# Will this change to a Trainium2 kernel pass its check?

The kernel runs 3 model parts in a row (gptneo, yuan, nllbd) on the 8 cores of one Trainium2 chip. It is written with Tile and Bass and kept as a source tree under src/, which a build step joins into one file. The check builds it, runs it in the instruction-level simulator with the race detector on, and compares the outputs with a reference. The source before the change passes.

## The change

~~~diff
--- a/src/common/layout.py
+++ b/src/common/layout.py
@@ -19,15 +19,16 @@
     "qk_cos": (114 * K, 2 * K, "qkv", "rope"),
     "qk_sin": (116 * K, 2 * K, "qkv", "rope"),
     "qk_rot": (118 * K, 2 * K, "qkv", "rope"),
-    **{f"k_raw{i}": (152 * K + 8 * K * i, 8 * K, "load", "keys1") for i in range(3)},
-    **{f"k_raw{i}": (56 * K - 8 * K * (i - 3), 8 * K, "keys0", "keys2") for i in range(3, 8)},
+    **{f"k_raw{i}": (152 * K + 8 * K * i, 8 * K, "load", "keys0") for i in range(3)},
+    **{f"k_raw{i}": (56 * K - 8 * K * (i - 3), 8 * K, "keys0", "keys1") for i in (3, 4)},
+    **{f"k_raw{i}": (152 * K + 8 * K * (i - 5), 8 * K, "sum0", "keys2") for i in (5, 6, 7)},
     **{f"k_t{i}": (64 * K + 8 * K * i, 8 * K, "keys0" if i < 5 else "keys2", "keys2") for i in range(8)},
     "s_t": (112 * K, 1 * K, "probs", "probs"),
     "p": (113 * K, 1 * K, "probs", "probs"),
-    "spread": (160 * K, 4 * K, "keys2", "probs"),
-    "p_blk": (164 * K, 4 * K, "probs", "values"),
-    "zeros": (159 * K, 1 * K, "keys2", "final"),
-    **{f"v_raw{i}": (8 * K * i, 8 * K, "qkv" if i < 3 else "probs", "values") for i in range(8)},
+    "spread": (148 * K, 4 * K, "rope", "probs"),
+    "p_blk": (118 * K, 4 * K, "probs", "values"),
+    "zeros": (205 * K + 512, 1 * K, "load", "final"),
+    **{f"v_raw{i}": (8 * K * i, 8 * K, "qkv", "values") for i in range(8)},
     "w_o": (128 * K, 8 * K, "keys2", "sum1"),
     "mix_t": (125 * K + 512, 512, "values", "part"),
     "yo_part0": (32 * K, 2 * K, "part", "sum1"),
@@ -41,7 +42,7 @@
     "mem_t": (118 * K, 6 * K, "memory", "ln2"),
     "kc_t": (124 * K, 768, "cross", "cross"),
     "vc": (124 * K + 768, 768, "cross", "crossmix"),
-    "rows3": (152 * K, 6 * K, "keys2", "final"),
+    "rows3": (152 * K, 6 * K, "probs", "final"),
     "xn3": (0, 2 * K, "self", "mlp"),
     "h3": (2 * K, 2 * K, "self", "mlp"),
     "q3_t": (4 * K, 256, "self", "cross"),
@@ -57,13 +58,13 @@
     "res_b": (16 * K, 2 * K, "mlp", "mlp"),
     "x_blk": (203 * K, 512, "load", "sum0"),
     "y0_blk": (203 * K + 512, 512, "sum0", "qkv"),
-    "y0_own": (203 * K, 512, "qkv", "selfmix"),
+    "y0_own": (203 * K, 512, "qkv", "crossmix"),
     "y1_blk0": (204 * K, 256, "sum1", "sum1"),
-    "y1_blk1": (204 * K + 256, 256, "sum1", "self"),
-    "v_new": (205 * K + 512, 1 * K, "qkv", "probs"),
+    "y1_blk1": (204 * K + 256, 256, "sum1", "crossmix"),
+    "v_new": (206 * K + 512, 1 * K, "qkv", "probs"),
     "q_bf": (123 * K, 512, "qkv", "rope"),
     "q_t": (204 * K + 512, 512, "qkv", "keys2"),
-    "pv_new": (124 * K, 512, "probs", "values"),
+    "pv_new": (122 * K, 512, "probs", "values"),
     "dot_junk": (123 * K + 512, 512, "qkv", "rope"),
     "stat": (205 * K, 256, "load", "final"),
     "rx_gptneo_parts": (176 * K, 4 * K, "load", "final"),
@@ -92,8 +93,8 @@
     "vec_rows1": (122 * K + 512, 256, "load", "load"),
     "gains_b": (122 * K + 768, 96, "load", "load"),
     "trig_b": (123 * K, 256, "load", "load"),
-    "vec_rows3": (158 * K, 256, "keys2", "probs"),
-    "gains3_b": (158 * K + 256, 96, "keys2", "probs"),
+    "vec_rows3": (158 * K, 256, "probs", "probs"),
+    "gains3_b": (158 * K + 256, 96, "probs", "probs"),
 }
 BANKS = {
     "vec_t1": (2, 1, "load", "load"),
@@ -136,28 +137,28 @@
     "s3_1": (0, 1, "selfmix", "selfmix"),
     "p3_t": (1, 1, "selfmix", "selfmix"),
     "mix3": (2, 1, "selfmix", "selfmix"),
-    "y1b": (3, 1, "selfmix", "selfmix"),
+    "y1b": (4, 1, "crossmix", "crossmix"),
     "c_t0": (0, 1, "cross", "cross"),
     "c_t1": (1, 1, "cross", "cross"),
     "cq": (3, 1, "cross", "cross"),
     "cs_0": (0, 1, "crossmix", "crossmix"),
-    "cs_1": (4, 1, "cross", "crossmix"),
+    "cs_1": (1, 1, "crossmix", "crossmix"),
     "cp_t": (5, 1, "crossmix", "crossmix"),
     "cmix": (3, 1, "crossmix", "crossmix"),
-    "m_t0": (1, 1, "mlp", "mlp"),
+    "m_t0": (0, 1, "mlp", "mlp"),
     "m_t1": (2, 1, "mlp", "mlp"),
     "hid3_0": (3, 1, "mlp", "mlp"),
     "hid3_1": (4, 1, "mlp", "mlp"),
     "part3_0": (5, 1, "mlp", "mlp"),
-    "part3_1": (0, 1, "mlp", "mlp"),
+    "part3_1": (1, 1, "mlp", "mlp"),
     "blk3": (1, 1, "final", "final"),
+    "warm_qkv": (1, 1, "keys1", "keys1"),
     "warm_v": (1, 1, "values", "values"),
     "warm_part": (1, 1, "part", "part"),
     "warm_ln1": (5, 1, "ln1", "ln1"),
     "warm_soft": (4, 1, "selfmix", "selfmix"),
     "warm_mix": (5, 1, "selfmix", "selfmix"),
     "warm_csoft": (2, 1, "crossmix", "crossmix"),
-    "warm_cmix": (1, 1, "crossmix", "crossmix"),
     "warm_ln3": (3, 1, "ln3", "ln3"),
     "warm_last": (2, 1, "final", "final"),
 }
--- a/src/nllbd/weights.py
+++ b/src/nllbd/weights.py
@@ -22,13 +22,12 @@
     _attention(env, "w_q", "w_k", "w_v")
 def second(env, arrived):
     env.stream.hold(arrived)
-    env.w_o3 = _full(env, "w_o", "w_o3")
     env.mem = env.sbuf("mem", [P, RT, D])
     env.stream.load(env.mem, env.ins["nllbd_mem"][:, :].rearrange("(r p) d -> p r d", p=P))
-    _attention(env, "w_cq")
+    env.w_o3 = _full(env, "w_o", "w_o3")
+    _attention(env, "w_ck", "w_cv", "w_cq")
 def third(env, arrived):
     env.stream.hold(arrived)
-    _attention(env, "w_ck", "w_cv")
     env.w_co3 = _full(env, "w_co", "w_co3")
     env.w_up3 = env.sbuf("w_up3", [P, KT, HID])
     env.stream.load(env.w_up3, _rows(env, "w_up"))
--- a/src/schedule.py
+++ b/src/schedule.py
@@ -15,39 +15,37 @@
         qkv.loads(env)
         consts.own_columns(env, k)
         consts.build(env, k)
+        prepare(env, k)
         h = prologue.norm(env, k)
         k.vecs1.finish(k)
         consts.trig(env, k)
         hid = up.run(env, k, h)
         part = down.run(env, hid)
-        for c in range(3, 8):
+        for c in (3, 4):
             cache.load(c)
         parts = combine.send(env, xch, part)
         for c in range(3):
             cache.turn(c)
+        for c in (5, 6, 7):
+            cache.load(c)
         y0 = combine.total(env, k, xch, parts)
-        cache.turn(3)
+        for c in (3, 4, 5):
+            cache.turn(c)
+        for c in range(6):
+            vals.load(c)
+        warm(env, k, "warm_qkv", 8)
         q = qkv.run(env, k, y0)
-        for c in range(3):
-            vals.load(c)
         outproj.own_columns(env, y0)
         probs.prepare(env, k)
-        prepare(env, k)
-        cache.turn(4)
+        outproj.loads(env)
+        for c in (6, 7):
+            vals.load(c)
+            cache.turn(c)
+        env.stream.store(env.outs[0][:, :], y0[:].rearrange("p r f -> p (r f)"))
+        s_t = scores.begin(env)
+        for c in range(8):
+            scores.chunk(env, q, cache, s_t, c)
         nllbd_weights.small(env, k)
-        s_t = scores.begin(env)
-        for c in range(4):
-            scores.chunk(env, q, cache, s_t, c)
-        for c in range(5, 8):
-            cache.turn(c)
-            scores.chunk(env, q, cache, s_t, c - 1)
-        scores.chunk(env, q, cache, s_t, 7)
-        for c in range(3, 6):
-            vals.load(c)
-        outproj.loads(env)
-        for c in range(6, 8):
-            vals.load(c)
-        env.stream.store(env.outs[0][:, :], y0[:].rearrange("p r f -> p (r f)"))
         p = probs.run(env, k, q, s_t)
         k.gains3.finish()
         k.vecs3.finish(k)
@@ -55,25 +53,25 @@
         mix = vals.run(p)
         sent0 = outproj.partial(env, xch, mix, 0)
         part1 = outproj.partial_sums(env, mix, 1)
-        warm(env, k, "warm_part", 8)
+        warm(env, k, "warm_part", 12)
         y1 = outproj.total(env, k, xch, sent0, 0)
         sent1 = outproj.send(xch, part1, 1)
         nllbd_weights.second(env, y1)
-        warm(env, k, "warm_ln1", 26)
+        warm(env, k, "warm_ln1", 22)
         res, heads = selfattn.run(env, k, xch, y1)
         mem = memory.turn(env, k)
+        warm(env, k, "warm_mix", 6)
         nllbd_weights.third(env, heads)
-        y1b = outproj.total(env, k, xch, sent1, 1)
-        warm(env, k, "warm_mix", 4)
         selfattn.finish(env, k, res, heads)
         memory.keys_values(env, k, mem)
         heads = cross.run(env, k, xch, res, mem)
+        y1b = outproj.total(env, k, xch, sent1, 1)
         for i, y in enumerate((y1, y1b)):
             env.stream.store(env.outs[1][:, i * 1024 : (i + 1) * 1024], y[:].rearrange("p r f -> p (r f)"))
-        warm(env, k, "warm_cmix", 10)
+        warm(env, k, "warm_csoft", 12)
         cross.finish(env, k, res, heads)
         warm(env, k, "warm_ln3", 9)
         part = mlp.run(env, k, res)
-        warm(env, k, "warm_last", 10)
+        warm(env, k, "warm_last", 13)
         final.run(env, k, xch, part)
 
--- a/src/yuan/values.py
+++ b/src/yuan/values.py
@@ -25,7 +25,7 @@
                         mix[:, i, :, :].rearrange("p a h -> p (a h)"), self.raw[c][:, i % CHUNK, u, :],
                         p.blk[:, u, i, :], start=False, stop=u == U - 1, skip_group_check=True,
                     )
-            if c > 2:
+            if 2 < c < CHUNKS - 1:
                 warm(self.env, self.k, "warm_v", 5)
         mix_t = self.env.sbuf("mix_t", [P, HEADS, P])
         nc.vector.tensor_copy(out=mix_t[:], in_=by_head)
~~~

## Review

The diff moves many byte ranges and banks in src/common/layout.py, among them k_raw5 to k_raw7, spread, zeros, pv_new and p_blk. Which offsets, sizes and first and last phases do the neighbouring entries of the table hold, and how does the head of the file define them?

~~~text
$ cat -n src/common/layout.py | sed -n '1,80p'
1	K = 1024
2	STAGES = (
3	    "load", "norm", "up", "down", "keys0", "sum0", "keys1", "qkv", "rope", "keys2", "probs", "values", "part", "sum1",
4	    "ln1", "self", "selfmix", "memory", "ln2", "cross", "crossmix", "ln3", "mlp", "final",
5	)
6	BUFFERS = {
7	    **{f"g_up{i}": (8 * K * i, 8 * K, "load", "up") for i in range(4)},
8	    **{f"g_down{i}": (32 * K + 8 * K * i, 8 * K, "load", "down") for i in range(4)},
9	    "x0": (104 * K, 2 * K, "load", "norm"),
10	    "x1": (106 * K, 2 * K, "load", "norm"),
11	    "xn": (108 * K, 4 * K, "norm", "norm"),
12	    "h": (112 * K, 4 * K, "norm", "up"),
13	    "hid": (116 * K, 2 * K, "up", "down"),
14	    "part": (118 * K, 4 * K, "down", "sum0"),
15	    **{f"w_{n}": (128 * K + 8 * K * i, 8 * K, "load", "qkv") for i, n in enumerate("qkv")},
16	    "y0_t": (104 * K, 4 * K, "qkv", "qkv"),
17	    "sq_junk": (108 * K, 4 * K, "qkv", "qkv"),
18	    "qk_s": (112 * K, 2 * K, "qkv", "rope"),
19	    "qk_cos": (114 * K, 2 * K, "qkv", "rope"),
20	    "qk_sin": (116 * K, 2 * K, "qkv", "rope"),
21	    "qk_rot": (118 * K, 2 * K, "qkv", "rope"),
22	    **{f"k_raw{i}": (152 * K + 8 * K * i, 8 * K, "load", "keys1") for i in range(3)},
23	    **{f"k_raw{i}": (56 * K - 8 * K * (i - 3), 8 * K, "keys0", "keys2") for i in range(3, 8)},
24	    **{f"k_t{i}": (64 * K + 8 * K * i, 8 * K, "keys0" if i < 5 else "keys2", "keys2") for i in range(8)},
25	    "s_t": (112 * K, 1 * K, "probs", "probs"),
26	    "p": (113 * K, 1 * K, "probs", "probs"),
27	    "spread": (160 * K, 4 * K, "keys2", "probs"),
28	    "p_blk": (164 * K, 4 * K, "probs", "values"),
29	    "zeros": (159 * K, 1 * K, "keys2", "final"),
30	    **{f"v_raw{i}": (8 * K * i, 8 * K, "qkv" if i < 3 else "probs", "values") for i in range(8)},
31	    "w_o": (128 * K, 8 * K, "keys2", "sum1"),
32	    "mix_t": (125 * K + 512, 512, "values", "part"),
33	    "yo_part0": (32 * K, 2 * K, "part", "sum1"),
34	    "yo_part1": (34 * K, 2 * K, "part", "sum1"),
35	    "w_o3": (64 * K, 16 * K, "part", "selfmix"),
36	    "w_co3": (80 * K, 16 * K, "part", "crossmix"),
37	    "w_up3": (96 * K, 8 * K, "part", "mlp"),
38	    "w_down3": (104 * K, 8 * K, "part", "mlp"),
39	    **{f"w_att3_{i}": (136 * K + 2 * K * i, 2 * K, "values", "cross") for i in range(6)},
40	    "mem": (112 * K, 6 * K, "sum1", "memory"),
41	    "mem_t": (118 * K, 6 * K, "memory", "ln2"),
42	    "kc_t": (124 * K, 768, "cross", "cross"),
43	    "vc": (124 * K + 768, 768, "cross", "crossmix"),
44	    "rows3": (152 * K, 6 * K, "keys2", "final"),
45	    "xn3": (0, 2 * K, "self", "mlp"),
46	    "h3": (2 * K, 2 * K, "self", "mlp"),
47	    "q3_t": (4 * K, 256, "self", "cross"),
48	    "k3_t": (4 * K + 256, 256, "self", "self"),
49	    "v3": (4 * K + 512, 256, "self", "selfmix"),
50	    "mix3": (4 * K + 768, 256, "selfmix", "crossmix"),
51	    "p3": (5 * K, 3 * K, "self", "crossmix"),
52	    "pn3": (8 * K, 1536, "self", "crossmix"),
53	    "pt3": (10 * K, 1536, "selfmix", "crossmix"),
54	    "hid3": (12 * K, 1 * K, "mlp", "mlp"),
55	    "part3": (13 * K, 2 * K, "mlp", "final"),
56	    "blk3": (15 * K, 256, "final", "final"),
57	    "res_b": (16 * K, 2 * K, "mlp", "mlp"),
58	    "x_blk": (203 * K, 512, "load", "sum0"),
59	    "y0_blk": (203 * K + 512, 512, "sum0", "qkv"),
60	    "y0_own": (203 * K, 512, "qkv", "selfmix"),
61	    "y1_blk0": (204 * K, 256, "sum1", "sum1"),
62	    "y1_blk1": (204 * K + 256, 256, "sum1", "self"),
63	    "v_new": (205 * K + 512, 1 * K, "qkv", "probs"),
64	    "q_bf": (123 * K, 512, "qkv", "rope"),
65	    "q_t": (204 * K + 512, 512, "qkv", "keys2"),
66	    "pv_new": (124 * K, 512, "probs", "values"),
67	    "dot_junk": (123 * K + 512, 512, "qkv", "rope"),
68	    "stat": (205 * K, 256, "load", "final"),
69	    "rx_gptneo_parts": (176 * K, 4 * K, "load", "final"),
70	    "rx_gptneo_y": (180 * K, 4 * K, "load", "final"),
71	    "rx_yuan_parts0": (184 * K, 2 * K, "load", "final"),
72	    "rx_yuan_y0": (186 * K, 2 * K, "load", "final"),
73	    "rx_yuan_parts1": (188 * K, 2 * K, "load", "final"),
74	    "rx_yuan_y1": (190 * K, 2 * K, "load", "final"),
75	    "rx_nllbd_self": (192 * K, 2 * K, "load", "final"),
76	    "rx_nllbd_cross": (194 * K, 2 * K, "load", "final"),
77	    "rx_nllbd_parts": (196 * K, 2 * K, "load", "final"),
78	    "rx_nllbd_y": (198 * K, 2 * K, "load", "final"),
79	    "ident": (200 * K, 256, "load", "final"),
80	    "ident_f": (200 * K + 256, 512, "load", "final"),
~~~

Those lines give stages and byte ranges: line 24 starts k_t5 at 104 K in keys2, while y0_t (line 16) and sq_junk (line 17) hold 104 K to 112 K in qkv, and the diff turns chunk 5 before qkv.run. What do the remaining table lines hold near zeros, v_new and the banks moved?

~~~text
$ cat -n src/common/layout.py | sed -n '80,159p'
80	    "ident_f": (200 * K + 256, 512, "load", "final"),
81	    "ident_8": (200 * K + 768, 256, "load", "final"),
82	    "ones": (201 * K, 256, "load", "final"),
83	    "ones_8": (201 * K + 256, 256, "load", "final"),
84	    "causal": (201 * K + 512, 256, "load", "final"),
85	    "place": (201 * K + 768, 32, "load", "probs"),
86	    "vecs1": (201 * K + 800, 32, "load", "up"),
87	    "vecs3": (201 * K + 832, 64, "load", "final"),
88	    "gains": (202 * K, 192, "load", "final"),
89	    "gains3": (202 * K + 192, 192, "load", "final"),
90	    "trig": (202 * K + 384, 512, "load", "rope"),
91	    "row_down": (122 * K, 512, "load", "sum0"),
92	    "vec_rows1": (122 * K + 512, 256, "load", "load"),
93	    "gains_b": (122 * K + 768, 96, "load", "load"),
94	    "trig_b": (123 * K, 256, "load", "load"),
95	    "vec_rows3": (158 * K, 256, "keys2", "probs"),
96	    "gains3_b": (158 * K + 256, 96, "keys2", "probs"),
97	}
98	BANKS = {
99	    "vec_t1": (2, 1, "load", "load"),
100	    "trig_t": (3, 1, "load", "load"),
101	    "vec_t3": (4, 1, "probs", "probs"),
102	    "x_t0": (0, 1, "norm", "norm"),
103	    "x_t1": (1, 1, "norm", "norm"),
104	    "up0": (2, 1, "up", "up"),
105	    "up1": (3, 1, "up", "up"),
106	    **{f"down{i}": (4 + i, 1, "down", "down") for i in range(4)},
107	    **{f"k_t{i}": (4 + i, 1, "keys0", "keys2") for i in range(4)},
108	    "y0": (0, 1, "sum0", "sum0"),
109	    "h_t0": (0, 1, "qkv", "qkv"),
110	    "h_t1": (1, 1, "qkv", "qkv"),
111	    "qk": (2, 1, "qkv", "qkv"),
112	    "v": (3, 1, "qkv", "qkv"),
113	    "q_t": (0, 1, "rope", "rope"),
114	    "s_t": (0, 1, "keys2", "probs"),
115	    "s": (1, 1, "probs", "probs"),
116	    **{f"p_t{i}": ((2, 5, 6, 7)[i], 1, "probs", "probs") for i in range(4)},
117	    "mix": (3, 1, "values", "part"),
118	    "yo0": (4, 1, "part", "part"),
119	    "yo1": (5, 1, "part", "part"),
120	    "yo2": (6, 1, "part", "part"),
121	    "yo3": (7, 1, "part", "part"),
122	    "mem_t0": (0, 1, "memory", "memory"),
123	    "mem_t1": (1, 1, "memory", "memory"),
124	    "mem_t2": (4, 1, "memory", "memory"),
125	    "kc": (5, 1, "ln2", "cross"),
126	    "vc": (2, 1, "ln2", "cross"),
127	    "y1": (3, 1, "sum1", "sum1"),
128	    "res0": (6, 1, "self", "mlp"),
129	    "res1": (7, 1, "self", "mlp"),
130	    "x3_t0": (0, 1, "self", "self"),
131	    "x3_t1": (1, 1, "self", "self"),
132	    "q3": (2, 1, "self", "self"),
133	    "k3": (3, 1, "self", "self"),
134	    "v3": (4, 1, "self", "self"),
135	    "s3_0": (5, 1, "self", "self"),
136	    "s3_1": (0, 1, "selfmix", "selfmix"),
137	    "p3_t": (1, 1, "selfmix", "selfmix"),
138	    "mix3": (2, 1, "selfmix", "selfmix"),
139	    "y1b": (3, 1, "selfmix", "selfmix"),
140	    "c_t0": (0, 1, "cross", "cross"),
141	    "c_t1": (1, 1, "cross", "cross"),
142	    "cq": (3, 1, "cross", "cross"),
143	    "cs_0": (0, 1, "crossmix", "crossmix"),
144	    "cs_1": (4, 1, "cross", "crossmix"),
145	    "cp_t": (5, 1, "crossmix", "crossmix"),
146	    "cmix": (3, 1, "crossmix", "crossmix"),
147	    "m_t0": (1, 1, "mlp", "mlp"),
148	    "m_t1": (2, 1, "mlp", "mlp"),
149	    "hid3_0": (3, 1, "mlp", "mlp"),
150	    "hid3_1": (4, 1, "mlp", "mlp"),
151	    "part3_0": (5, 1, "mlp", "mlp"),
152	    "part3_1": (0, 1, "mlp", "mlp"),
153	    "blk3": (1, 1, "final", "final"),
154	    "warm_v": (1, 1, "values", "values"),
155	    "warm_part": (1, 1, "part", "part"),
156	    "warm_ln1": (5, 1, "ln1", "ln1"),
157	    "warm_soft": (4, 1, "selfmix", "selfmix"),
158	    "warm_mix": (5, 1, "selfmix", "selfmix"),
159	    "warm_csoft": (2, 1, "crossmix", "crossmix"),
~~~

The diff rewrites first and last stages in src/common/layout.py, and line 24 still names keys2 as the first stage of k_t5. Which lines of src/ use BUFFERS, STAGES or BANKS, and where are k_t and k_raw tiles requested?

~~~text
$ grep -rnE 'BUFFERS|STAGES|BANKS|k_t|k_raw|def sbuf|def psum|\.free\(|release' src
src/nllbd/selfattn.py:13:    k_t = env.sbuf("k3_t", [P, P])
src/nllbd/selfattn.py:14:    nc.scalar.activation(out=k_t[:], in_=kk[:], func=ACT.Identity, bias=k.vecs3["nllbd_b_k"])
src/nllbd/selfattn.py:20:    s = attend.scores(env, k, ("s3_0", "s3_1"), q_t, k_t, k.causal[:])
src/nllbd/cross.py:8:    s = attend.scores(env, k, ("cs_0", "cs_1"), q_t, mem.k_t)
src/nllbd/memory.py:28:    mem.k_t = env.sbuf("kc_t", [P, MEM])
src/nllbd/memory.py:29:    scale_shift(env, 1, mem.k_t[:], mem.kc[:], None, k.vecs3["nllbd_b_ck"])
src/nllbd/attend.py:22:def scores(env, k, banks, q_t, k_t, mask=None):
src/nllbd/attend.py:23:    nc, n, out = env.nc, k_t.shape[1], []
src/nllbd/attend.py:29:        nc.tensor.matmul(s[:], q_t[rows, :], k_t[rows, :], start=mask is None, stop=True)
src/common/arena.py:1:from src.common.layout import BANKS, BUFFERS, STAGES
src/common/arena.py:5:    order = {s: i for i, s in enumerate(STAGES)}
src/common/arena.py:6:    rows = [("sbuf", n, *r) for n, r in BUFFERS.items()] + [("psum", n, *r) for n, r in BANKS.items()]
src/common/arena.py:18:    def sbuf(self, name, shape, dtype):
src/common/arena.py:19:        at, size = BUFFERS[name][:2]
src/common/arena.py:25:    def psum(self, name, shape, dtype):
src/common/arena.py:26:        bank = BANKS[name][0]
src/common/layout.py:2:STAGES = (
src/common/layout.py:6:BUFFERS = {
src/common/layout.py:22:    **{f"k_raw{i}": (152 * K + 8 * K * i, 8 * K, "load", "keys1") for i in range(3)},
src/common/layout.py:23:    **{f"k_raw{i}": (56 * K - 8 * K * (i - 3), 8 * K, "keys0", "keys2") for i in range(3, 8)},
src/common/layout.py:24:    **{f"k_t{i}": (64 * K + 8 * K * i, 8 * K, "keys0" if i < 5 else "keys2", "keys2") for i in range(8)},
src/common/layout.py:98:BANKS = {
src/common/layout.py:107:    **{f"k_t{i}": (4 + i, 1, "keys0", "keys2") for i in range(4)},
src/common/env.py:22:    def sbuf(self, name, shape, dtype=BF16):
src/common/env.py:24:    def psum(self, name, shape, dtype=F32):
src/common/exchange.py:2:BUFFERS = {
src/common/exchange.py:20:        self.rx = {n: self.env.sbuf("rx_" + n, s, BF16) for n, s in BUFFERS.items()}
src/yuan/scores.py:10:                s_t[:, head, b : b + 1], keys.k_t[c][:, i, g, :], q.q_t[:, head, b : b + 1], start=True, stop=True
src/yuan/keys.py:11:        self.raw, self.k_t = {}, []
src/yuan/keys.py:13:        raw = self.raw[c] = self.env.sbuf(f"k_raw{c}", [P, CHUNK, U, E])
src/yuan/keys.py:17:        self.k_t.append(self.env.sbuf(f"k_t{c}", [P, CHUNK, G, P]))
src/yuan/keys.py:20:            bank = self.env.psum(f"k_t{turn % 4}", [P, G, U, SUB], BF16)
src/yuan/keys.py:23:            copy(self.env, ENGINES[turn % 8], self.k_t[c][:, i, :, :], bank[:].rearrange("p g u s -> p g (u s)"))
~~~

The grep shows src/common/arena.py line 5 as a user of STAGES and lines 6, 19 and 26 as users of BUFFERS and BANKS, and src/yuan/keys.py line 17 as the request for k_t. Open hazards: k_t5 over y0_t and sq_junk, bank 1 of warm_qkv over h_t1, k_raw5 to 7 over k_raw0 to 2. Does arena.py refuse an overlap, release by order of request, or check nothing while kernel code runs?

~~~text
$ cat -n src/common/arena.py | sed -n '1,60p'
1	from src.common.layout import BANKS, BUFFERS, STAGES
2	BANK = 2048
3	SIZE = {"float32": 4, "bfloat16": 2}
4	def check():
5	    order = {s: i for i, s in enumerate(STAGES)}
6	    rows = [("sbuf", n, *r) for n, r in BUFFERS.items()] + [("psum", n, *r) for n, r in BANKS.items()]
7	    for i, (kind, name, at, size, first, last) in enumerate(rows):
8	        assert order[first] <= order[last], name
9	        for kind2, name2, at2, size2, first2, last2 in rows[:i]:
10	            bytes_meet = kind == kind2 and at < at2 + size2 and at2 < at + size
11	            lives_meet = order[first] <= order[last2] and order[first2] <= order[last]
12	            assert not (bytes_meet and lives_meet), f"{name} and {name2} share {kind} bytes while both live"
13	class Arena:
14	    def __init__(self, tc, stack):
15	        check()
16	        self._sbuf = stack.enter_context(tc.sbuf_pool(name="arena", bufs=1))
17	        self._psum = stack.enter_context(tc.psum_pool(name="banks", bufs=1))
18	    def sbuf(self, name, shape, dtype):
19	        at, size = BUFFERS[name][:2]
20	        need = SIZE[dtype.name] if hasattr(dtype, "name") else 4
21	        for n in shape[1:]:
22	            need *= n
23	        assert need <= size, f"{name} needs {need} bytes, the plan has {size}"
24	        return self._sbuf.tile(list(shape), dtype, name=name, tag=name, offset=at)
25	    def psum(self, name, shape, dtype):
26	        bank = BANKS[name][0]
27	        return self._psum.tile(list(shape), dtype, name=name, tag=name, offset=bank * BANK)
~~~

src/common/arena.py lines 7 to 12 compare the byte ranges and stages of the table, and lines 24 and 27 place tiles at fixed offsets, without a stage test at request; release order is not shown. The diff leaves k_t5 at keys2, so the table test cannot see turn(5) moved ahead of qkv.run. Which tile and offset does turn write, and with which engines?

~~~text
$ cat -n src/yuan/keys.py | sed -n '1,40p'
1	from src.common.env import BF16, P
2	from src.common.turn import copy
3	from src.yuan.config import CHUNK, CHUNKS, E, G, SUB, U
4	ENGINES = (0, 1, 0, 0, 1, 0, 1, 0)
5	def groups_of(cache):
6	    return cache[:, :, :, :].rearrange("b k s e -> (b k s e)").rearrange("(i p x) -> p i x", p=P, x=U * E)
7	class Keys:
8	    def __init__(self, env, k):
9	        self.env, self.k = env, k
10	        self.src = groups_of(env.ins["yuan_k_past"])
11	        self.raw, self.k_t = {}, []
12	    def load(self, c):
13	        raw = self.raw[c] = self.env.sbuf(f"k_raw{c}", [P, CHUNK, U, E])
14	        self.env.stream.load(raw, self.src[:, c * CHUNK : (c + 1) * CHUNK, :], raw[:].rearrange("p i u e -> p i (u e)"))
15	    def turn(self, c):
16	        nc, raw = self.env.nc, self.raw[c]
17	        self.k_t.append(self.env.sbuf(f"k_t{c}", [P, CHUNK, G, P]))
18	        for i in range(CHUNK):
19	            turn = c * CHUNK + i
20	            bank = self.env.psum(f"k_t{turn % 4}", [P, G, U, SUB], BF16)
21	            for u in range(U):
22	                nc.tensor.transpose(bank[:, :, u, :], raw[:, i, u, :], self.k.ident[:])
23	            copy(self.env, ENGINES[turn % 8], self.k_t[c][:, i, :, :], bank[:].rearrange("p g u s -> p g (u s)"))
~~~

src/common/layout.py lines 16 and 17 give y0_t and sq_junk the bytes of k_t5, and the diff calls qkv.run after turn(5). Which instructions of qkv.run request and write those two tiles, and does q depend on them?

~~~text
$ cat -n src/yuan/qkv.py | sed -n '1,60p'
1	from src.common.env import ACT, ALU, BF16, F32, P
2	from src.common.norm import rms_scale
3	from src.common.stream import LONGEST
4	from src.common.turn import turn_columns
5	from src.yuan.config import D, EPS, HEADS, KT, SCALE
6	class Query:
7	    pass
8	def loads(env):
9	    env.w_qkv = []
10	    for n in "qkv":
11	        w = env.sbuf("w_" + n, [P, KT, 256])
12	        env.stream.load(w, env.ins["yuan_w_" + n][:, :].rearrange("(p j) n -> p j n", p=P), longest=LONGEST)
13	        env.w_qkv.append(w)
14	def run(env, k, y0):
15	    nc = env.nc
16	    flat = y0[:].rearrange("p r f -> p (r f)")
17	    junk = env.sbuf("sq_junk", [P, D])
18	    rstd, rstd_q = rms_scale(env, k.stat, junk[:], flat, D, EPS, SCALE)
19	    h = env.sbuf("y0_t", [P, KT, P])
20	    turn_columns(env, k, h, flat, ("h_t0", "h_t1"), k.gains["yuan_g_a"])
21	    qk, v = env.psum("qk", [P, 512]), env.psum("v", [P, 256])
22	    for j in range(KT):
23	        for acc, w in zip((qk[:, 0:256], qk[:, 256:512], v[:]), env.w_qkv):
24	            first = j == 0 and w is not env.w_qkv[1]
25	            nc.tensor.matmul(acc, h[:, j, :], w[:, j, :], start=first, stop=j == KT - 1, skip_group_check=True)
26	    out = Query()
27	    s = env.sbuf("qk_s", [P, 4, 2, 64], F32)
28	    s_flat = s[:].rearrange("p h c e -> p (h c e)")
29	    nc.scalar.activation(out=s_flat[:, 0:256], in_=qk[:, 0:256], func=ACT.Copy, scale=rstd_q)
30	    nc.scalar.activation(out=s_flat[:, 256:512], in_=qk[:, 256:512], func=ACT.Copy, scale=rstd)
31	    out.v = env.sbuf("v_new", [P, HEADS, P], F32)
32	    nc.vector.tensor_scalar(
33	        out=out.v[:].rearrange("p h e -> p (h e)"), in0=v[:], scalar1=rstd, scalar2=None, op0=ALU.mult
34	    )
35	    rot = _turn(env, k, s)
36	    q = env.sbuf("q_bf", [P, HEADS, P])
37	    nc.vector.tensor_copy(out=q[:], in_=rot[:, 0:2, :])
38	    turned = env.psum("q_t", [P, HEADS, P], BF16)
39	    for head in range(HEADS):
40	        nc.tensor.transpose(turned[:, head, :], q[:, head, :], k.ident[:])
41	    out.q_t = env.sbuf("q_t", [P, HEADS, P])
42	    nc.vector.tensor_copy(out=out.q_t[:], in_=turned[:])
43	    out.s_new = k.stat[:, 32:34]
44	    dots = env.sbuf("dot_junk", [P, P], F32)
45	    for head in range(HEADS):
46	        nc.vector.tensor_tensor_reduce(
47	            out=dots[:], in0=rot[:, head, :], in1=rot[:, 2 + head, :], scale=1.0, scalar=0.0, op0=ALU.mult, op1=ALU.add,
48	            accum_out=k.stat[:, 32 + head : 33 + head],
49	        )
50	    return out
51	def _turn(env, k, s):
52	    nc = env.nc
53	    cos, sin = env.sbuf("qk_cos", [P, 4, 2, 64], F32), env.sbuf("qk_sin", [P, 4, 2, 64], F32)
54	    for i, t in enumerate((cos, sin)):
55	        trig = k.trig[:, i, :].unsqueeze(1).to_broadcast([P, 8, 64])
56	        nc.vector.tensor_tensor(
57	            out=t[:].rearrange("p h c e -> p (h c) e"), in0=s[:].rearrange("p h c e -> p (h c) e"), in1=trig, op=ALU.mult
58	        )
59	    rot = env.sbuf("qk_rot", [P, 4, P], F32)
60	    nc.vector.tensor_tensor(out=rot[:, :, 0:64], in0=cos[:, :, 0, :], in1=sin[:, :, 1, :], op=ALU.subtract)
~~~

src/yuan/keys.py lines 17 and 23 request and write k_t5 before qkv.run; src/yuan/qkv.py lines 17 and 19 then take its bytes, and line 41 makes q_t, which depends on them. Which docs lines say whether an overlapping request waits for the older tile's last use, or fails, and how large SBUF may be for v_new's new end?

~~~text
$ grep -rnE 'overlap|deadlock|[Ss]tale|SBUF_SIZE|sbuf_size|released? (before|after|when)|last (use|access|read)|out of memory|KiB' docs
(library or docs, not printed)
~~~

docs/SKILL.md line 38 states 224 KiB of SBUF per partition, of which about 208 KiB is usable, more than v_new's new end at 206 K plus 512 plus 1 K, so capacity closes; the docs lines did not show how an overlapping request behaves. Which lines of lib/concourse handle a pool tile with an explicit offset, its release and a cycle of waits?

~~~text
$ grep -rnE '[Dd]eadlock|overlapping tile|tile.*overlap|overlap.*tile|release.*(offset|overlap|address)|offset.*release|stale|already released|use.after' lib/concourse
(library or docs, not printed)
~~~

In lib/concourse/tile_scheduler.py, lines 119 to 146 are for a scheduling frame that found something parked for good: they call a hook and then raise a deadlock exception, with the text of slot waits added if it is not empty; if the hook itself raises, its exception goes out instead. Which tiles count as slots was not shown. In the files lib/concourse/tile*, which lines describe a tile with offset and tag, the slot it takes, and the release of its predecessor there?

~~~text
$ grep -rnE 'tile[a-z_]*\.pyi?.*NOPE|slot_waits|slot wait|(same|shared?|overlap[a-z]*) (bytes|slots?|addresses|range)|offset: int \| None|bytes .*overlap|fixed offset|explicit offset|waits? for .*(release|slot)|implicit(ly)? release|auto.?release' lib/concourse
(library or docs, not printed)
~~~

That grep pointed to lib/concourse/tile_rust.pyi line 128 for the tile's offset parameter and to line 1070 for pairs of tensors sharing bytes. Does the text around line 128 say what follows when y0_t is requested on bytes of k_t5, whose readers in scores come later in program order?

~~~text
$ cat -n lib/concourse/tile_rust.pyi | sed -n '100,178p'
(library or docs, not printed)
~~~

The text around lib/concourse/tile_rust.pyi line 128 gives a signature and no rule for shared bytes, so those lines did not show the outcome. Do pages under docs/ say what pool.tile with an offset does when the older tile on those bytes still has readers later in the program?

~~~text
$ grep -rnE '`offset|offset=[a-z0-9]|tile\(.*offset|same slot|live tile|rotat.*(wait|release)|(tile|slot).*(is|are|gets?) released|DeadlockException|Deadlock detected|slot waits?' docs
(library or docs, not printed)
~~~

That grep pointed to docs/trainium-docs/programming-models/02-tile.md lines 48 to 65: tiles with offsets may overlap and Tile adds waits, but line 48 was cut short. What does the section say of a tile, like k_t5, read after a newer tile such as y0_t has been written on its bytes?

~~~text
$ cat -n docs/trainium-docs/programming-models/02-tile.md | sed -n '44,68p'
(library or docs, not printed)
~~~

The section in docs/trainium-docs/programming-models/02-tile.md, line 48, answers for tiles placed with offset=: Tile holds back the first write to such a tile until all uses are over of the tiles that were written before it on the same bytes (line 65 adds that auto_bufs ignores offset= and chooses every address itself). For sq_junk and y0_t that includes the scores read of k_t5, which needs q_t. Does the check report that cycle?

## Verdict

1. The change calls turn(3), turn(4) and turn(5) before qkv.run. Before, only chunks 0 to 3 were turned ahead of it, and chunk 5 came among the scores calls.
2. src/yuan/keys.py lines 17 and 23 request and write k_t5. src/common/layout.py line 24 places it at 64 K + 5 * 8 K = 104 K, up to 112 K. Lines 16 and 17 place y0_t at 104 K to 108 K and sq_junk at 108 K to 112 K.
3. The table test (src/common/arena.py lines 7 to 12) compares byte ranges and declared stages. k_t5 still declares keys2, after qkv, so this pair is not refused. Reading the changed rows against the printed rows found no clash; the last rows of BANKS stand in the diff.
4. Tile makes the first write of sq_junk and y0_t wait for the last use of k_t5. That use is src/yuan/scores.py line 10, which also reads q_t. src/yuan/qkv.py lines 19 to 25 and 29 to 42 derive q_t from y0_t. So qkv waits for scores and scores waits for qkv: a cycle. This weighs most and likely fires.
5. SBUF capacity closes: v_new ends at 207 K + 512, below the about 208 KiB usable of the 224 KiB (docs/SKILL.md line 38). k_raw5 to k_raw7 start after turns 0 to 2, the last uses of k_raw0 to k_raw2.
6. Still open, unread: stream queue order and hold, the exchange semaphores around y1b, and the w_att3 numbering. The cycle likely precedes them.

Forecast: deadlock.

## The check

~~~text
tile_stack_gptneo_yuan_nllbd.py: 33 modules, 1136 lines
E   concourse.bass_interp.DeadlockException: Deadlock detected!
E   Tile w_o_937 (needed by I-2395, InstRemoteWaitInc from src/common/stream.py:12) is waiting for a slot of tag 'w_o' (without tag= or offset=, a tile's tag is its name) of pool 'arena' (bufs=1); live tiles on the bytes of that tag's free slots: w_q_205.
E   Tile sq_junk_816 (needed by I-817, InstActivation from src/common/norm.py:30) is waiting for a slot of tag 'sq_junk' (without tag= or offset=, a tile's tag is its name) of pool 'arena' (bufs=1); live tiles on the bytes of that tag's free slots: k_t5_736.
E   If tiles on the same bytes must be live at the same time, give one of them other bytes, for example with offset= or a larger ring window.
Core 0 deadlocked waiting for tile slot w_o_937 (space=SB, bytes=1048576, tag=Some("w_o_arena_95")) in I-2395
Core 0 deadlocked waiting for tile slot sq_junk_816 (space=SB, bytes=524288, tag=Some("sq_junk_arena_95")) in I-817
(cores stuck: [0]; every core's waits and its program are in check.log)
1 failed
~~~

## Finding the cause

The check reports a deadlock with waits that fit the cycle: sq_junk_816 waits for a slot on the bytes of live k_t5_736, and w_o_937 waits for w_q_205, which qkv.run still has to read. In the changed schedule, which calls surround turn(5)?

~~~text
$ cat -n src/schedule.py | sed -n '1,77p'
1	from src.common import consts, exchange
2	from src.common.warm import prepare, warm
3	from src.gptneo import combine, down, prologue, up
4	from src.nllbd import cross, final, memory, mlp, selfattn
5	from src.nllbd import weights as nllbd_weights
6	from src.yuan import keys, outproj, probs, qkv, scores, values
7	def run(env):
8	    with env.tc.manual_schedule(), exchange.Exchange(env) as xch:
9	        k = consts.loads(env)
10	        cache = keys.Keys(env, k)
11	        vals = values.Values(env, k)
12	        prologue.loads(env)
13	        for c in range(3):
14	            cache.load(c)
15	        qkv.loads(env)
16	        consts.own_columns(env, k)
17	        consts.build(env, k)
18	        prepare(env, k)
19	        h = prologue.norm(env, k)
20	        k.vecs1.finish(k)
21	        consts.trig(env, k)
22	        hid = up.run(env, k, h)
23	        part = down.run(env, hid)
24	        for c in (3, 4):
25	            cache.load(c)
26	        parts = combine.send(env, xch, part)
27	        for c in range(3):
28	            cache.turn(c)
29	        for c in (5, 6, 7):
30	            cache.load(c)
31	        y0 = combine.total(env, k, xch, parts)
32	        for c in (3, 4, 5):
33	            cache.turn(c)
34	        for c in range(6):
35	            vals.load(c)
36	        warm(env, k, "warm_qkv", 8)
37	        q = qkv.run(env, k, y0)
38	        outproj.own_columns(env, y0)
39	        probs.prepare(env, k)
40	        outproj.loads(env)
41	        for c in (6, 7):
42	            vals.load(c)
43	            cache.turn(c)
44	        env.stream.store(env.outs[0][:, :], y0[:].rearrange("p r f -> p (r f)"))
45	        s_t = scores.begin(env)
46	        for c in range(8):
47	            scores.chunk(env, q, cache, s_t, c)
48	        nllbd_weights.small(env, k)
49	        p = probs.run(env, k, q, s_t)
50	        k.gains3.finish()
51	        k.vecs3.finish(k)
52	        nllbd_weights.first(env)
53	        mix = vals.run(p)
54	        sent0 = outproj.partial(env, xch, mix, 0)
55	        part1 = outproj.partial_sums(env, mix, 1)
56	        warm(env, k, "warm_part", 12)
57	        y1 = outproj.total(env, k, xch, sent0, 0)
58	        sent1 = outproj.send(xch, part1, 1)
59	        nllbd_weights.second(env, y1)
60	        warm(env, k, "warm_ln1", 22)
61	        res, heads = selfattn.run(env, k, xch, y1)
62	        mem = memory.turn(env, k)
63	        warm(env, k, "warm_mix", 6)
64	        nllbd_weights.third(env, heads)
65	        selfattn.finish(env, k, res, heads)
66	        memory.keys_values(env, k, mem)
67	        heads = cross.run(env, k, xch, res, mem)
68	        y1b = outproj.total(env, k, xch, sent1, 1)
69	        for i, y in enumerate((y1, y1b)):
70	            env.stream.store(env.outs[1][:, i * 1024 : (i + 1) * 1024], y[:].rearrange("p r f -> p (r f)"))
71	        warm(env, k, "warm_csoft", 12)
72	        cross.finish(env, k, res, heads)
73	        warm(env, k, "warm_ln3", 9)
74	        part = mlp.run(env, k, res)
75	        warm(env, k, "warm_last", 13)
76	        final.run(env, k, xch, part)
~~~

The message names src/common/stream.py line 12 as the place of the load of w_o that waits. A moved turn(5) also changes when k_raw5 is freed. How does stream.load order loads?

~~~text
$ cat -n src/common/stream.py | sed -n '1,60p'
1	RING = 10
2	LONGEST = 1024
3	class Stream:
4	    def __init__(self, tc):
5	        self.tc, self.nc = tc, tc.nc
6	        self.sems = [tc.alloc_semaphore(f"stream{i}") for i in range(RING)]
7	        self.count = 0
8	        self.groups = 0
9	    def load(self, tile, src, dst=None, longest=None):
10	        sem = self.sems[self.count % RING]
11	        self.count += 1
12	        with self.tc.tile_critical(name=f"load{self.count}", done={(sem, 16): [tile[:]]}):
13	            self.nc.sync.dma_start(
14	                out=tile[:] if dst is None else dst, in_=src, max_dma_last_dim=longest
15	            ).then_inc(sem, 16)
16	    def hold(self, tile):
17	        self.nc.sync.keepalive_nop([self.nc.sync.lower_ap(tile[:])])
18	    def group(self, tile, pairs, engine):
19	        sem = self.tc.alloc_semaphore(f"small{self.groups}")
20	        self.groups += 1
21	        with self.tc.tile_critical(name=f"small{self.groups}", done={(sem, 16 * len(pairs)): [tile[:]]}):
22	            for dst, src in pairs:
23	                engine.dma_start(out=dst, in_=src).then_inc(sem, 16)
24	    def store(self, dst, src):
25	        return self.nc.sync.dma_start(out=dst, in_=src)
~~~

src/schedule.py lines 32 to 37 confirm turn(5) ahead of qkv.run, and src/common/stream.py line 13 puts each load on the sync queue, where w_o stands behind vals.load(0) to (5). Giving y0_t and sq_junk other bytes keeps the early turn. Does rms_scale read its junk tile after writing it?

~~~text
$ cat -n src/common/norm.py | sed -n '1,50p'
1	from src.common.env import ACT, ALU, AXIS, F32
2	def inverse_root(env, stat, x):
3	    env.nc.gpsimd.tensor_tensor(out=x, in0=x, in1=stat[:, 63:64], op=ALU.pow)
4	def layer_stats(env, stat, chunks, eps):
5	    nc, n = env.nc, len(chunks)
6	    parts = stat[:, 0 : 6 * n].rearrange("p (n s) -> p n s", s=6)
7	    for i, chunk in enumerate(chunks):
8	        nc.vector.bn_stats(out=parts[:, i, :], in_=chunk)
9	    mv = stat[:, 24:26]
10	    nc.vector.bn_aggr(out=mv, in_=parts)
11	    mean, rstd, shift = stat[:, 24:25], stat[:, 26:27], stat[:, 27:28]
12	    nc.vector.tensor_scalar(out=rstd, in0=stat[:, 25:26], scalar1=eps, scalar2=None, op0=ALU.add)
13	    inverse_root(env, stat, rstd)
14	    nc.vector.tensor_scalar(out=shift, in0=mean, scalar1=rstd, scalar2=-1.0, op0=ALU.mult, op1=ALU.mult)
15	    return mean, rstd, shift
16	def normalize(env, out, chunks, mean, rstd, shift):
17	    nc, at = env.nc, 0
18	    for i, chunk in enumerate(chunks):
19	        n = chunk.shape[1]
20	        if i % 2 == 0:
21	            nc.vector.tensor_scalar(
22	                out=out[:, at : at + n], in0=chunk, scalar1=mean, scalar2=rstd, op0=ALU.subtract, op1=ALU.mult
23	            )
24	        else:
25	            nc.scalar.activation(out=out[:, at : at + n], in_=chunk, func=ACT.Identity, bias=shift, scale=rstd)
26	        at += n
27	def rms_scale(env, stat, junk, x, width, eps, factor):
28	    nc = env.nc
29	    total, rstd, scaled = stat[:, 28:29], stat[:, 29:30], stat[:, 30:31]
30	    nc.scalar.activation(out=junk, in_=x, func=ACT.Square, accum_out=total)
31	    nc.vector.tensor_scalar(out=rstd, in0=total, scalar1=1.0 / width, scalar2=eps, op0=ALU.mult, op1=ALU.add)
32	    inverse_root(env, stat, rstd)
33	    nc.vector.tensor_scalar(out=scaled, in0=rstd, scalar1=factor, scalar2=None, op0=ALU.mult)
34	    return rstd, scaled
~~~

Candidate bytes for sq_junk and y0_t are 120 K to 128 K, where the layout gives tiles, among them row_down, q_bf, dot_junk, pv_new, mix_t and k_t7. Which lines of src/ request row_down, part, q_bf, dot_junk, sq_junk, y0_t and pv_new?

~~~text
$ grep -rnE 'row_down|sbuf\("part"|"q_bf"|"dot_junk"|"sq_junk"|"y0_t"|"pv_new"|"mix_t"|"trig_b"|"zeros"|"spread"' src
src/gptneo/down.py:11:    part = env.sbuf("part", [P, D])
src/gptneo/combine.py:7:    sum_blocks(env, k, acc[:], [parts[:, r, :] for r in range(8)], extra=k.x_blk[:], row=k.row_down[:])
src/common/warm.py:3:    k.zeros = env.sbuf("zeros", [P, 512])
src/common/consts.py:44:    k.trig_b = env.sbuf("trig_b", [1, 2, 64])
src/common/consts.py:48:    k.row_down = env.sbuf("row_down", [1, 2 * P])
src/common/consts.py:49:    env.stream.group(k.row_down, [(k.row_down[:], ins["gptneo_b_down"][:].rearrange("(o n) -> o n", o=1))], nc.scalar)
src/common/layout.py:16:    "y0_t": (104 * K, 4 * K, "qkv", "qkv"),
src/common/layout.py:17:    "sq_junk": (108 * K, 4 * K, "qkv", "qkv"),
src/common/layout.py:28:    "spread": (148 * K, 4 * K, "rope", "probs"),
src/common/layout.py:30:    "zeros": (205 * K + 512, 1 * K, "load", "final"),
src/common/layout.py:33:    "mix_t": (125 * K + 512, 512, "values", "part"),
src/common/layout.py:65:    "q_bf": (123 * K, 512, "qkv", "rope"),
src/common/layout.py:67:    "pv_new": (122 * K, 512, "probs", "values"),
src/common/layout.py:68:    "dot_junk": (123 * K + 512, 512, "qkv", "rope"),
src/common/layout.py:92:    "row_down": (122 * K, 512, "load", "sum0"),
src/common/layout.py:95:    "trig_b": (123 * K, 256, "load", "load"),
src/yuan/probs.py:9:    k.spread = env.sbuf("spread", [P, HEADS, U, SEQS, HEADS, SUB])
src/yuan/probs.py:45:    out.pv = env.sbuf("pv_new", [P, HEADS, P])
src/yuan/values.py:30:        mix_t = self.env.sbuf("mix_t", [P, HEADS, P])
src/yuan/qkv.py:17:    junk = env.sbuf("sq_junk", [P, D])
src/yuan/qkv.py:19:    h = env.sbuf("y0_t", [P, KT, P])
src/yuan/qkv.py:36:    q = env.sbuf("q_bf", [P, HEADS, P])
src/yuan/qkv.py:44:    dots = env.sbuf("dot_junk", [P, P], F32)
~~~

In src/common/norm.py, lines 27 to 34 write the junk tile at line 30 and do not read it. The request grep shows row_down read by src/gptneo/combine.py line 7 in the y0 sum, before qkv.run, and q_bf and dot_junk requested after y0_t. Does moving sq_junk and y0_t to 120 K and 124 K break the cycle?

The message shows sq_junk_816, written at src/common/norm.py line 30, waiting for the bytes of live k_t5_736. The changed loop at src/schedule.py lines 32 and 33 turns chunk 5 before qkv.run at line 37, but k_t5 (src/common/layout.py line 24 in the listing before the change, 104 K to 112 K) contains y0_t and sq_junk (lines 16 and 17). k_t5 is last read by scores.chunk at line 47, which needs q_t, and qkv.run makes q_t from y0_t, so neither side can start. w_o_937 waits in turn for w_q_205, which the stuck qkv.run has still to read. The table kept keys2 as the first stage of k_t5, so its check missed the overlap.

~~~diff
--- a/src/common/layout.py
+++ b/src/common/layout.py
@@ -13,8 +13,8 @@
     "hid": (116 * K, 2 * K, "up", "down"),
     "part": (118 * K, 4 * K, "down", "sum0"),
     **{f"w_{n}": (128 * K + 8 * K * i, 8 * K, "load", "qkv") for i, n in enumerate("qkv")},
-    "y0_t": (104 * K, 4 * K, "qkv", "qkv"),
-    "sq_junk": (108 * K, 4 * K, "qkv", "qkv"),
+    "y0_t": (124 * K, 4 * K, "qkv", "qkv"),
+    "sq_junk": (120 * K, 4 * K, "qkv", "qkv"),
     "qk_s": (112 * K, 2 * K, "qkv", "rope"),
     "qk_cos": (114 * K, 2 * K, "qkv", "rope"),
     "qk_sin": (116 * K, 2 * K, "qkv", "rope"),
@@ -22,7 +22,7 @@
     **{f"k_raw{i}": (152 * K + 8 * K * i, 8 * K, "load", "keys0") for i in range(3)},
     **{f"k_raw{i}": (56 * K - 8 * K * (i - 3), 8 * K, "keys0", "keys1") for i in (3, 4)},
     **{f"k_raw{i}": (152 * K + 8 * K * (i - 5), 8 * K, "sum0", "keys2") for i in (5, 6, 7)},
-    **{f"k_t{i}": (64 * K + 8 * K * i, 8 * K, "keys0" if i < 5 else "keys2", "keys2") for i in range(8)},
+    **{f"k_t{i}": (64 * K + 8 * K * i, 8 * K, "keys0" if i < 5 else "keys1" if i < 6 else "keys2", "keys2") for i in range(8)},
     "s_t": (112 * K, 1 * K, "probs", "probs"),
     "p": (113 * K, 1 * K, "probs", "probs"),
     "spread": (148 * K, 4 * K, "rope", "probs"),
@@ -62,10 +62,10 @@
     "y1_blk0": (204 * K, 256, "sum1", "sum1"),
     "y1_blk1": (204 * K + 256, 256, "sum1", "crossmix"),
     "v_new": (206 * K + 512, 1 * K, "qkv", "probs"),
-    "q_bf": (123 * K, 512, "qkv", "rope"),
+    "q_bf": (123 * K, 512, "rope", "rope"),
     "q_t": (204 * K + 512, 512, "qkv", "keys2"),
     "pv_new": (122 * K, 512, "probs", "values"),
-    "dot_junk": (123 * K + 512, 512, "qkv", "rope"),
+    "dot_junk": (123 * K + 512, 512, "rope", "rope"),
     "stat": (205 * K, 256, "load", "final"),
     "rx_gptneo_parts": (176 * K, 4 * K, "load", "final"),
     "rx_gptneo_y": (180 * K, 4 * K, "load", "final"),
~~~

The build should accept the table, with k_t5 starting in keys1 beside no live tile, and should schedule qkv.run before the scores read of k_t5. The kernel likely passes; the stream order and the moved y1b total were not traced, so a later fault there remains possible.

~~~text
tile_stack_gptneo_yuan_nllbd.py: 33 modules, 1136 lines
Relative error of output 0 in the simulator: 2.730e-03
Relative error of output 1 in the simulator: 4.047e-03
Relative error of output 2 in the simulator: 6.748e-03
1 passed
~~~

The fix was run again with one part left out at a time (lines of the changed kernel):
- src/common/layout.py:16: needed; without it: E   AssertionError: k_t5 and y0_t share sbuf bytes while both live
- src/common/layout.py:25: not needed, the check passes without it.
- src/common/layout.py:65: needed; without it: E   AssertionError: q_bf and sq_junk share sbuf bytes while both live
- src/common/layout.py:68: needed; without it: E   AssertionError: dot_junk and sq_junk share sbuf bytes while both live

What is left of the fix, which passes:

~~~diff
--- a/src/common/layout.py
+++ b/src/common/layout.py
@@ -13,8 +13,8 @@
     "hid": (116 * K, 2 * K, "up", "down"),
     "part": (118 * K, 4 * K, "down", "sum0"),
     **{f"w_{n}": (128 * K + 8 * K * i, 8 * K, "load", "qkv") for i, n in enumerate("qkv")},
-    "y0_t": (104 * K, 4 * K, "qkv", "qkv"),
-    "sq_junk": (108 * K, 4 * K, "qkv", "qkv"),
+    "y0_t": (124 * K, 4 * K, "qkv", "qkv"),
+    "sq_junk": (120 * K, 4 * K, "qkv", "qkv"),
     "qk_s": (112 * K, 2 * K, "qkv", "rope"),
     "qk_cos": (114 * K, 2 * K, "qkv", "rope"),
     "qk_sin": (116 * K, 2 * K, "qkv", "rope"),
@@ -62,10 +62,10 @@
     "y1_blk0": (204 * K, 256, "sum1", "sum1"),
     "y1_blk1": (204 * K + 256, 256, "sum1", "crossmix"),
     "v_new": (206 * K + 512, 1 * K, "qkv", "probs"),
-    "q_bf": (123 * K, 512, "qkv", "rope"),
+    "q_bf": (123 * K, 512, "rope", "rope"),
     "q_t": (204 * K + 512, 512, "qkv", "keys2"),
     "pv_new": (122 * K, 512, "probs", "values"),
-    "dot_junk": (123 * K + 512, 512, "qkv", "rope"),
+    "dot_junk": (123 * K + 512, 512, "rope", "rope"),
     "stat": (205 * K, 256, "load", "final"),
     "rx_gptneo_parts": (176 * K, 4 * K, "load", "final"),
     "rx_gptneo_y": (180 * K, 4 * K, "load", "final"),
~~~

## Why

In src/schedule.py the change put cache.turn(5) ahead of qkv.run, while k_t5 lay at 104 K to 112 K, on the bytes of y0_t and sq_junk. The scores read k_t5 together with q_t, and q_t depends on the activation that writes sq_junk. That activation waited for k_t5's bytes: a cycle, and the build's deadlock names sq_junk_816 and live k_t5_736. The table check let the overlap through because k_t5 still declared keys2. With both tiles moved to 120 K to 128 K, and q_bf and dot_junk declared from rope, the check passed; the runs do not isolate y0_t's share. Turning chunk 5 before qkv.run failed with sq_junk and y0_t on k_t5's bytes; the source before the change, which turned it later, and the version with both tiles elsewhere passed.

Read before the verdict: src/common/layout.py:1-80, src/common/layout.py:80-159, src/common/arena.py:1-60, src/yuan/keys.py:1-40, src/yuan/qkv.py:1-60, lib/concourse/tile_rust.pyi:100-178, docs/trainium-docs/programming-models/02-tile.md:44-68.
